# Will this change to a Trainium2 kernel pass its check?

The kernel runs 3 model parts in a row (gemma, jetmoe, whisper) on the 8 cores of one Trainium2 chip. It is written with Tile and Bass and kept as a source tree under src/, which a build step joins into one file. The check builds it, runs it in the instruction-level simulator with the race detector on, and compares the outputs with a reference. The source before the change passes.

## The change

~~~diff
--- a/src/jetmoe/fallback.py
+++ b/src/jetmoe/fallback.py
@@ -3,9 +3,9 @@
 from src.common.arena import Space
 from src.common.base import ACTF, ALU, AX, BF16, F32, I32, N_CORES, P, ts
 from src.common.constants import select
-from src.common.evacuate import scaled
+from src.common.evacuate import scaled_blocks
 from src.common.exchange import gather_over_cores, sum_over_cores
-from src.common.matmul import turn
+from src.common.matmul import accumulate, turn
 from src.common.norms import rsqrt_by_root, square_sum
 from src.common.plan import DENSE
 from src.jetmoe.config import (
@@ -41,11 +41,10 @@
 class Scratch:
     def __init__(self, k):
         tile = Space(k.program.arena, "dense", DENSE, {}).tile
-        self.w = tile("w", "w", [P, NF * 512])
+        self.w = tile("w", "w", [P, 3, D])
         self.x, self.h, self.junk = (tile("x", n, [P, D]) for n in ("x", "h", "junk"))
         self.act = tile("x", "act", [P, 2 * P], F32)
-        self.rows = tile("x", "rows", [P, 512], F32)
-        self.hid = tile("hid", "hid", [P, NF, P])
+        self.hid = tile("x", "hid", [P, P])
         self.hT = tile("hid", "hT", [P, ND, P])
         self.gates = tile("hid", "gates", [P, E])
         self.mine = tile("hid", "mine", [P, E], F32)
@@ -58,23 +57,24 @@
         (bass.ds(rank * REST + NEXT_D, REST), slice(FIRST, DSL)),
     )
 def gather_x(k):
-    move = partial(k.stream.aside, k.nc.gpsimd)
+    move, n = partial(k.stream.aside, k.nc.gpsimd), OWN + P * DSL // D
     x = k.nc.dram_tensor("dense_x", [T, D], BF16)
-    own, owned = k.nc.dram_tensor("dense_own", [OWN, D], BF16), k.nc.dram_tensor("dense_owned", [T - P, D], BF16)
-    ahead = k.nc.dram_tensor("dense_ahead", [P, DSL], BF16)
-    first = k.nc.dram_tensor("dense_first", [N_CORES * P, DSL], BF16)
-    move([(own[:, :], k.sx[OWN : 2 * OWN, :]), (ahead[:, :], k.x_ahead[:])])
-    gather_over_cores(k.tc, own[:, :], owned[:, :])
-    gather_over_cores(k.tc, ahead[:, :], first[:, :])
-    parts = first[:, :].rearrange("(r p) f -> p r f", r=N_CORES)
-    for lo, hi, at in ((0, NEXT_D, slice(0, FIRST)), (NEXT_D, D, slice(FIRST, DSL))):
-        move([(x[0:P, lo:hi].rearrange("p (r f) -> p r f", r=N_CORES), parts[:, :, at])])
-    rows = owned[:, :].rearrange("(r i b) d -> b r i d", r=N_CORES, b=OTHERS)
+    own, every = k.nc.dram_tensor("dense_own", [n, D], BF16), k.nc.dram_tensor("dense_every", [N_CORES * n, D], BF16)
+    def first_tile(rows):
+        return rows.rearrange("a (b f) -> (a b) f", f=DSL)
+    move([(own[0:OWN, :], k.sx[OWN : 2 * OWN, :]), (first_tile(own[OWN:n, :]), k.x_ahead[:])])
+    gather_over_cores(k.tc, own[:, :], every[:, :])
+    for r in range(N_CORES):
+        mine = first_tile(every[r * n + OWN : (r + 1) * n, :])
+        move([(x[0:P, every_at], mine[:, at]) for every_at, at in (
+            (ts(r, FIRST), slice(0, FIRST)), (slice(NEXT_D + r * REST, NEXT_D + (r + 1) * REST), slice(FIRST, DSL))
+        )])
+    rows = every[:, :].rearrange("(r n) d -> r n d", r=N_CORES)[:, 0:OWN, :].rearrange("r (i b) d -> b r i d", b=OTHERS)
     for b in range(OTHERS):
         move([(x[ts(b + 1, P), :].rearrange("(r i) d -> r i d", r=N_CORES), rows[b])])
     return x
 def normalize(k, s, x_rows, tokens):
-    nc, dve = k.nc, k.nc.vector
+    nc, dve, half = k.nc, k.nc.vector, ND // 2
     k.stream.aside(nc.gpsimd, [(s.x[:], x_rows), (s.gates[:], k.ins["gates"][tokens, :])])
     dve.tensor_tensor(s.mine[:], s.gates[:], k.is_mine[:], ALU.mult)
     dve.tensor_reduce(s.weight[:], s.mine[:], AX.X, ALU.add)
@@ -82,47 +82,37 @@
     dve.memset(s.eps[:], EPS)
     rsqrt_by_root(nc, s.rstd[:], s.std[:], s.ssq[:], 1.0 / D, s.eps[:])
     dve.tensor_scalar(s.h[:], s.x[:], s.rstd[:], None, ALU.mult)
-    with k.tc.For_i(0, ND, 1) as j:
-        turned, one = s.ps[0][:].bitcast(BF16)[:, 0:P], bass.ds(j, 1)
-        block = s.h[:].rearrange("p (q j) -> p j q", j=ND)[:, one, :].rearrange("p o q -> p (o q)")
-        turn(nc, [turned], [block], k.const.ident)
-        scaled(nc, "vector", s.hT[:, one, :].rearrange("p o t -> p (o t)"), turned, k.gT[:, one])
-def add_product(k, ps, lhsT, rhs):
-    k.nc.tensor.matmul(ps, lhsT, rhs, start=False, stop=True, skip_group_check=True)
-def row_of(ap, n):
-    return ap[:, bass.ds(n, 1), :].rearrange("p o c -> p (o c)")
-def project(k, s):
-    nc, n, weights = k.nc, 2, []
-    places = {(m, i): s.ps[2 + 2 * m + i][:, 0:P] for m in range(2) for i in range(n)}
-    with k.tc.For_i(0, NF // n, 1) as f:
+    blocks = s.h[:].rearrange("p (q j) -> p j q", j=ND)
+    for n in range(2):
+        turned = s.ps[n][:].bitcast(BF16).rearrange("p (j t) -> p j t", j=half)
+        turn(nc, [turned[:, j, :] for j in range(half)], [blocks[:, n * half + j, :] for j in range(half)], k.const.ident)
+        scaled_blocks(nc, "vector", s.hT[:, ts(n, half), :], turned, k.gT[:, ts(n, half)])
+def project(k, s, part, tokens):
+    nc, n = k.nc, D // 512
+    rows = [s.ps[4 + c] for c in range(n)]
+    for ps in rows:
+        nc.vector.memset(ps[:], 0.0)
+    with k.tc.For_i(0, NF, 1) as f:
+        move = partial(k.stream.aside, nc.gpsimd)
         for m, name in enumerate(("w_gate", "w_up")):
             v = k.ins[name][:, :, :].rearrange("o (p j) f -> p (o j) f", p=P)
-            weights.append(s.w[:, ts(m, ND * n * P)].rearrange("p (j f) -> p j f", j=ND))
-            k.stream.aside(nc.gpsimd, [(weights[m], v[:, :, bass.ds(f * (n * P), n * P)])])
-        for ps in places.values():
-            nc.vector.memset(ps, 0.0)
-        with k.tc.For_i(0, ND, 1) as j:
-            for (m, i), ps in places.items():
-                add_product(k, ps, row_of(weights[m], j)[:, ts(i, P)], row_of(s.hT[:], j))
-        for i in range(n):
-            nc.scalar.activation(s.act[:, ts(i, P)], places[0, i], ACTF.Silu)
-            nc.vector.tensor_tensor(row_of(s.hid[:], f * n + i), places[1, i], s.act[:, ts(i, P)], ALU.mult)
-def project_down(k, s, part, tokens):
-    nc, n = k.nc, 512
-    with k.tc.For_i(0, D // n, 1) as c:
-        cols = bass.ds(c * n, n)
-        v = k.ins["w_down"][:, :, :].rearrange("o (fb p) d -> p (o fb) d", p=P)
-        w = s.w[:].rearrange("p (f d) -> p f d", f=NF)
-        k.stream.aside(nc.gpsimd, [(w, v[:, :, cols])])
-        ps = s.ps[6][:]
-        nc.vector.memset(ps, 0.0)
-        with k.tc.For_i(0, NF, 1) as f:
-            add_product(k, ps, row_of(s.hid[:], f), row_of(w, f))
-        nc.vector.tensor_scalar(s.rows[:], ps, s.weight[:], None, ALU.mult)
-        k.stream.aside(nc.gpsimd, [(part[tokens, cols], s.rows[:])])
+            w = s.w[:, m, :].rearrange("p (j f) -> p j f", j=ND)
+            move([(w, v[:, :, bass.ds(f * P, P)])])
+            accumulate(nc, s.ps[2 + m][:, 0:P], [(w[:, j, :], s.hT[:, j, :]) for j in range(ND)])
+        move([(s.w[:, 2, :], k.ins["w_down"][:, bass.ds(f * P, P), :].rearrange("o p d -> p (o d)"))])
+        nc.scalar.activation(s.act[:, 0:P], s.ps[2][:, 0:P], ACTF.Silu)
+        nc.vector.tensor_tensor(s.hid[:], s.ps[3][:, 0:P], s.act[:, 0:P], ALU.mult)
+        for c, ps in enumerate(rows):
+            nc.tensor.matmul(
+                ps[:], s.hid[:], s.w[:, 2, ts(c, 512)], start=False, stop=True, skip_group_check=True
+            )
+    out = s.w[:, 0:2, :].rearrange("p m d -> p (m d)").bitcast(F32)
+    for c, ps in enumerate(rows):
+        nc.vector.tensor_scalar(out[:, ts(c, 512)], ps[:], s.weight[:], None, ALU.mult)
+    k.stream.aside(nc.gpsimd, [(part[tokens, :], out)])
 def add_shared(k, s, part, rank, move):
     dve = k.nc.vector
-    own = s.w[0:OWN, 0 : 2 * D].bitcast(F32)
+    own = s.w[0:OWN, 0:2, :].rearrange("p m d -> p (m d)").bitcast(F32)
     rows = [(own[ts(b, ROWS)], part[bass.ds(rank * ROWS + (b + 1) * P, ROWS), :]) for b in range(OTHERS)]
     by_tile = s.x[0:OWN, :]
     move([*rows, *((by_tile[ts(b, ROWS)], k.sx[OWN + b : 2 * OWN : OTHERS, :]) for b in range(OTHERS))])
@@ -147,15 +137,14 @@
     with tc.For_i(0, TB, 1) as b:
         tokens = bass.ds(b * P, P)
         normalize(k, s, x[tokens, :], tokens)
-        project(k, s)
-        project_down(k, s, part, tokens)
+        project(k, s, part, tokens)
     rank = k.program.rank("gpsimd")
     add_shared(k, s, part, rank, move)
     sum_over_cores(tc, part[:, :], total[:, :])
     columns = s.act[:]
     move([(columns[:, mine], total[0:P, every]) for every, mine in own_ranges(rank)])
     dve.tensor_copy(k.x_ahead[:], columns)
-    own = s.w[0:OWN, 0 : 2 * D].bitcast(F32)
+    own = s.w[0:OWN, 0:2, :].rearrange("p m d -> p (m d)").bitcast(F32)
     move([(own[ts(b, ROWS)], total[bass.ds(rank * ROWS + (b + 1) * P, ROWS), :]) for b in range(OTHERS)])
     dve.tensor_copy(s.x[0:OWN, :], own)
     move([(k.sx[OWN + b : 2 * OWN : OTHERS, :], s.x[ts(b, ROWS), :]) for b in range(OTHERS)])
~~~

## Review

The diff rewrites the dense fallback in src/jetmoe/fallback.py: it moves hid into the region named x, reshapes w, and swaps add_product for accumulate and scaled for scaled_blocks. This first look, taken from the diff itself, asks how Scratch places its tiles and where the banks s.ps come from.

~~~text
$ cat -n src/jetmoe/fallback.py | sed -n '1,80p'
1	from functools import partial
2	import concourse.bass as bass
3	from src.common.arena import Space
4	from src.common.base import ACTF, ALU, AX, BF16, F32, I32, N_CORES, P, ts
5	from src.common.constants import select
6	from src.common.evacuate import scaled
7	from src.common.exchange import gather_over_cores, sum_over_cores
8	from src.common.matmul import turn
9	from src.common.norms import rsqrt_by_root, square_sum
10	from src.common.plan import DENSE
11	from src.jetmoe.config import (
12	    AHEAD, CAP, D, DSL, E, EPS, FIRST, N_BANKS, ND, NEXT_D, NF, OTHERS, OWN, REST, ROWS, T, TB, WIN,
13	)
14	def overflow_limits(k):
15	    pool, n = k.nc.gpsimd, N_CORES + 2
16	    k.groups = k.tile("keep", "groups", [P, 2, n])
17	    pool.memset(k.groups[:], 0.0)
18	    pool.tensor_tensor(
19	        k.groups[:, 0, 0:N_CORES], k.before[:, 1 : N_CORES + 1], k.before[:, 0:N_CORES], ALU.subtract
20	    )
21	    pool.memset(k.groups[:, 0, N_CORES : N_CORES + 1], 1.0)
22	    pool.memset(k.groups[:, 1, N_CORES:n], 1.0)
23	    k.limit = k.tile("keep", "limit", [n, 1], F32)
24	    pool.memset(k.limit[:], float(WIN))
25	    for row, most in ((N_CORES, CAP), (N_CORES + 1, AHEAD)):
26	        select(pool, k.limit[:], ALU.not_equal, float(most), -row, 1, 0)
27	def overflow_counts(k):
28	    nc, n = k.nc, N_CORES + 2
29	    over = k.tile("keep", "over", [n, E + 1], F32)
30	    nc.vector.tensor_scalar(over[:, 0:E], k.routing["counts"], k.limit[:], None, ALU.is_gt)
31	    nc.vector.tensor_reduce(over[:, E : E + 1], over[:, 0:E], AX.X, ALU.add)
32	    k.over = k.tile("keep", "over16", [n, 1])
33	    nc.vector.tensor_copy(k.over[:], over[:, E : E + 1])
34	def overflow_flag(k):
35	    nc, n = k.nc, N_CORES + 2
36	    place = k.bank(4, [1, 1])
37	    nc.tensor.matmul(place[:], k.over[:], k.const.ones[0:n, 0:1], start=True, stop=True)
38	    k.flag = k.tile("keep", "flag", [1, 1], I32)
39	    nc.vector.tensor_copy(k.flag[:], place[:])
40	    k.overflows = nc.values_load(k.flag[:], min_val=0, max_val=(N_CORES + 2) * E)
41	class Scratch:
42	    def __init__(self, k):
43	        tile = Space(k.program.arena, "dense", DENSE, {}).tile
44	        self.w = tile("w", "w", [P, NF * 512])
45	        self.x, self.h, self.junk = (tile("x", n, [P, D]) for n in ("x", "h", "junk"))
46	        self.act = tile("x", "act", [P, 2 * P], F32)
47	        self.rows = tile("x", "rows", [P, 512], F32)
48	        self.hid = tile("hid", "hid", [P, NF, P])
49	        self.hT = tile("hid", "hT", [P, ND, P])
50	        self.gates = tile("hid", "gates", [P, E])
51	        self.mine = tile("hid", "mine", [P, E], F32)
52	        self.ps = [k.bank(i, [P, 512]) for i in range(N_BANKS)]
53	        for n in ("weight", "ssq", "eps", "std", "rstd"):
54	            setattr(self, n, tile("hid", n, [P, 1], F32))
55	def own_ranges(rank):
56	    return (
57	        (bass.ds(rank * FIRST, FIRST), slice(0, FIRST)),
58	        (bass.ds(rank * REST + NEXT_D, REST), slice(FIRST, DSL)),
59	    )
60	def gather_x(k):
61	    move = partial(k.stream.aside, k.nc.gpsimd)
62	    x = k.nc.dram_tensor("dense_x", [T, D], BF16)
63	    own, owned = k.nc.dram_tensor("dense_own", [OWN, D], BF16), k.nc.dram_tensor("dense_owned", [T - P, D], BF16)
64	    ahead = k.nc.dram_tensor("dense_ahead", [P, DSL], BF16)
65	    first = k.nc.dram_tensor("dense_first", [N_CORES * P, DSL], BF16)
66	    move([(own[:, :], k.sx[OWN : 2 * OWN, :]), (ahead[:, :], k.x_ahead[:])])
67	    gather_over_cores(k.tc, own[:, :], owned[:, :])
68	    gather_over_cores(k.tc, ahead[:, :], first[:, :])
69	    parts = first[:, :].rearrange("(r p) f -> p r f", r=N_CORES)
70	    for lo, hi, at in ((0, NEXT_D, slice(0, FIRST)), (NEXT_D, D, slice(FIRST, DSL))):
71	        move([(x[0:P, lo:hi].rearrange("p (r f) -> p r f", r=N_CORES), parts[:, :, at])])
72	    rows = owned[:, :].rearrange("(r i b) d -> b r i d", r=N_CORES, b=OTHERS)
73	    for b in range(OTHERS):
74	        move([(x[ts(b + 1, P), :].rearrange("(r i) d -> r i d", r=N_CORES), rows[b])])
75	    return x
76	def normalize(k, s, x_rows, tokens):
77	    nc, dve = k.nc, k.nc.vector
78	    k.stream.aside(nc.gpsimd, [(s.x[:], x_rows), (s.gates[:], k.ins["gates"][tokens, :])])
79	    dve.tensor_tensor(s.mine[:], s.gates[:], k.is_mine[:], ALU.mult)
80	    dve.tensor_reduce(s.weight[:], s.mine[:], AX.X, ALU.add)
~~~

Scratch places its tiles through Space(k.program.arena, "dense", DENSE, {}) at line 43 and takes banks with k.bank at line 52; where those sit was not shown. The hazards are region overflow of x and w, shared bytes, and banks. This look, from those names, asks which lines define DENSE, the config sizes, k.bank, stream.aside and the helpers in the diff.

~~~text
$ grep -rnE 'DENSE\b|\b(N_BANKS|NF|ND|OWN|OTHERS|ROWS|REST|FIRST|NEXT_D|DSL|TB|T|D)\b.* = |def (bank|aside|scaled_blocks|scaled|accumulate|turn|gather_over_cores|sum_over_cores|rank|_?exchange|values_load)\b|fallback' src
src/jetmoe/config.py:2:T = 512
src/jetmoe/config.py:3:TB = T // P
src/jetmoe/config.py:4:D = 2048
src/jetmoe/config.py:5:NEXT_D = 1280
src/jetmoe/config.py:6:ND = D // P
src/jetmoe/config.py:9:NF = F // P
src/jetmoe/config.py:14:FIRST, REST = NEXT_D // N_CORES, (D - NEXT_D) // N_CORES
src/jetmoe/config.py:17:OTHERS = TB - 1
src/jetmoe/config.py:18:ROWS = P // N_CORES
src/jetmoe/config.py:19:OWN = OTHERS * ROWS
src/jetmoe/config.py:24:N_BANKS = 8
src/jetmoe/config.py:45:DSL = D // N_CORES
src/jetmoe/fallback.py:10:from src.common.plan import DENSE
src/jetmoe/fallback.py:43:        tile = Space(k.program.arena, "dense", DENSE, {}).tile
src/jetmoe/order.py:18:from src.jetmoe.fallback import overflow_counts, overflow_flag, overflow_limits, recompute_dense
src/jetmoe/order.py:116:def fallback(k):
src/whisper/cross_kv.py:16:    def bank():
src/whisper/cross_kv.py:79:            units[f"T{f}{n}"] = transpose(f, n)
src/whisper/config.py:2:T = 96
src/whisper/config.py:3:D = 1280
src/whisper/config.py:8:NF = 6
src/schedule.py:53:    jetmoe.fallback(j)
src/gemma/config.py:2:T = 512
src/gemma/config.py:4:D = 2304
src/common/evacuate.py:6:def scaled(nc, engine, out, src, scale):
src/common/evacuate.py:10:def scaled_blocks(nc, engine, out, src, columns):
src/common/arena.py:3:N_BANKS = 8
src/common/arena.py:19:    def bank(self, name, shape, dtype, bank):
src/common/arena.py:50:    def bank(self, role, shape, dtype=F32, turn=0):
src/common/stream.py:83:    def aside(self, queue, pieces):
src/common/plan.py:31:DENSE = {"w": (0, 24576), "hid": (110592, 11264), "x": (65728, 16384)}
src/common/plan.py:68:check_apart([WHISPER["x"], *WHISPER_LOADED], DENSE.values())
src/common/plan.py:69:check_apart([JETMOE[r] for r in ("mine0", "mine1")], [*DENSE.values(), *(WHISPER[r] for r in WHISPER)])
src/common/plan.py:70:check_apart([JETMOE[r] for r in ("x", "ws", "rows", "keep", "recv", "early", "hs_all")], DENSE.values())
src/common/matmul.py:3:def accumulate(nc, out, pairs, start=True, stop=True, raises=None, **how):
src/common/matmul.py:20:def turn(nc, outs, blocks, ident, raises=None):
src/common/exchange.py:133:def sum_over_cores(tc, part, total):
src/common/exchange.py:135:def gather_over_cores(tc, part, every):
src/common/program.py:14:    def rank(self, engine):
~~~

src/common/plan.py:31 gives DENSE regions w (0, 24576), hid and x (65728, 16384); the new x region carries x, h, junk, act, hid. The body of k.bank was not shown, only arena.py:19 and 50. This look, from that result, asks how Space and bank in src/common/arena.py place tiles.

~~~text
$ cat -n src/common/arena.py | sed -n '1,75p'
1	from src.common.base import BF16, BYTES, F32, product
2	SBUF_BYTES = 212992
3	N_BANKS = 8
4	BANK_BYTES = 2048
5	def rounded(n, to=32):
6	    return (n + to - 1) // to * to
7	def overlap(a, b):
8	    return a[0] < b[0] + b[1] and b[0] < a[0] + a[1]
9	def check_apart(one, other):
10	    shared = [(a, b) for a in one for b in other if overlap(a, b)]
11	    assert not shared, shared
12	class Arena:
13	    def __init__(self, sbuf, psum):
14	        self.sbuf, self.psum, self.count = sbuf, psum, 0
15	    def place(self, name, shape, dtype, at):
16	        size = product(shape[1:]) * BYTES[dtype]
17	        assert 0 <= at and at + size <= SBUF_BYTES and at % 32 == 0, (name, at, size)
18	        return self.sbuf.tile(list(shape), dtype, name=name, offset=at)
19	    def bank(self, name, shape, dtype, bank):
20	        size = product(shape[1:]) * BYTES[dtype]
21	        assert bank * BANK_BYTES + size <= N_BANKS * BANK_BYTES, (name, bank, size)
22	        self.count += 1
23	        return self.psum.tile(list(shape), dtype, name=f"{name}_{self.count}", offset=bank * BANK_BYTES)
24	class Space:
25	    def __init__(self, arena, layer, regions, banks):
26	        self.arena, self.layer, self.regions, self.banks = arena, layer, regions, banks
27	        ranges = sorted(regions.values())
28	        for n, one in enumerate(ranges):
29	            check_apart([one], ranges[n + 1 :])
30	        assert sum(ranges[-1]) <= SBUF_BYTES, (layer, ranges[-1])
31	        self.used = dict.fromkeys(regions, 0)
32	    def tile(self, region, name, shape, dtype=BF16, at=None):
33	        first, size = self.regions[region]
34	        need = rounded(product(shape[1:]) * BYTES[dtype])
35	        if at is None:
36	            at = self.used[region]
37	            self.used[region] += need
38	        assert at + need <= size, (self.layer, region, name, at, need, size)
39	        return self.arena.place(f"{self.layer}_{name}", shape, dtype, first + at)
40	    def lay(self, owner, region, dtype=BF16, **shapes):
41	        for name, shape in shapes.items():
42	            if isinstance(shape, tuple):
43	                tiles = [self.tile(region, f"{name}{i}", shape[1], dtype) for i in range(shape[0])]
44	            else:
45	                tiles = self.tile(region, name, shape, dtype)
46	            setattr(owner, name, tiles)
47	    def free(self, *regions):
48	        for region in regions:
49	            self.used[region] = 0
50	    def bank(self, role, shape, dtype=F32, turn=0):
51	        banks = role if isinstance(role, int) else self.banks[role]
52	        if not isinstance(banks, int):
53	            banks = banks[turn % len(banks)]
54	        return self.arena.bank(f"{self.layer}_{role}", shape, dtype, banks)
~~~

The grep placed the definition of aside at src/common/stream.py:83 and named no body. Every load and store in the changed loop passes through it. This look, from that line, asks which engine issues the moves and whether aside waits for completion.

~~~text
$ cat -n src/common/stream.py | sed -n '50,115p'
50	        while self.taken <= piece:
51	            self.ring.take(self.engine, self.first + self.taken)
52	            self.taken += 1
53	        slots = self.ring.slots
54	        return slots[(self.first + piece) % len(slots)][:, ts(at, P)]
55	    def used(self, n, instruction, *sems):
56	        piece = n // self.per_piece
57	        self.left[piece] -= 1
58	        self.signals.signal(instruction, *sems, *([] if self.left[piece] else [self.ring.freed]))
59	class Stream:
60	    def __init__(self, tc, sections):
61	        self.tc, self.nc, self.sections, self.turn = tc, tc.nc, sections, 0
62	    def load(self, name, loads, after=None, flight=SLOTS, **how):
63	        sync, landed = self.nc.sync, []
64	        with self.sections.counted(name, "load", SLOTS) as section:
65	            if after is not None:
66	                start_after(self.tc, section.marker, after)
67	            fed = [(ring, pieces) for ring, pieces in loads if isinstance(ring, Ring)]
68	            slots = fed and fed[0][0].next(sum(len(pieces) for _, pieces in fed))
69	            if slots:
70	                section.mark(sync.nop(), self._turn(), slots)
71	            for tiles, pieces in loads:
72	                for piece in pieces:
73	                    if isinstance(tiles, Ring):
74	                        tiles.issue(sync, *piece, **how)
75	                        continue
76	                    if len(landed) >= flight:
77	                        section.wait(sync, landed[-flight])
78	                    load = sync.dma_start(out=piece[0], in_=piece[1])
79	                    landed.append(section.mark(load, self._turn(), tiles, by=16))
80	    def _turn(self):
81	        n, self.turn = self.turn, (self.turn + 1) % SLOTS
82	        return n
83	    def aside(self, queue, pieces):
84	        for dst, src in pieces:
85	            queue.dma_start(out=dst, in_=src)
86	    def store(self, pieces, queue=None):
87	        for dst, src in pieces:
88	            (queue or self.nc.sync).dma_start(out=dst, in_=src)
89	    def behind(self, instruction, pieces):
90	        for n, (dst, src) in enumerate(pieces):
91	            load = self.nc.sync.dma_start(out=dst, in_=src)
92	            if n == 0:
93	                start_after(self.tc, load.ins, instruction)
94	    def one_by_one(self, pieces):
95	        return [lambda instruction, piece=piece: self.behind(instruction, [piece]) for piece in pieces]
~~~

The grep placed accumulate at src/common/matmul.py:3 and turn at line 20. The diff calls accumulate without keyword arguments where add_product had used skip_group_check on a cleared bank. This look, from those lines, asks which start and stop flags accumulate sets and how turn treats eight blocks written into one bank.

~~~text
$ cat -n src/common/matmul.py | sed -n '1,45p'
1	from src.common.base import BF16, P
2	from src.common.evacuate import copy
3	def accumulate(nc, out, pairs, start=True, stop=True, raises=None, **how):
4	    pairs = list(pairs)
5	    for n, (lhsT, rhs) in enumerate(pairs):
6	        last = nc.tensor.matmul(out, lhsT, rhs, start=start and n == 0, stop=stop and n == len(pairs) - 1, **how)
7	        if raises is not None:
8	            raises[0].signal(last, *(raises[1] if n == len(pairs) - 1 else ()))
9	    return last
10	def accumulate_in_parts(nc, out, pairs, cuts):
11	    pairs, last = list(pairs), None
12	    for n, (lhsT, rhs) in enumerate(pairs):
13	        if n in cuts:
14	            yield last
15	        last = nc.tensor.matmul(out, lhsT, rhs, start=n == 0, stop=n == len(pairs) - 1)
16	def multiply_used(nc, out, lhsT, rhs, register, whole, **how):
17	    if not whole:
18	        out, rhs = out.shape_from_register(register), rhs.shape_from_register(register)
19	    return nc.tensor.matmul(out, lhsT, rhs, skip_group_check=True, **how)
20	def turn(nc, outs, blocks, ident, raises=None):
21	    for n, (out, block) in enumerate(zip(outs, blocks)):
22	        rows = block.shape[0]
23	        last = nc.tensor.transpose(out, block, ident[0:rows, 0:rows])
24	        if raises is not None:
25	            raises[0].signal(last, *(raises[1] if n == len(outs) - 1 else ()))
26	    return last
27	def multiply_out(k, engine, out, role, pairs, turns=0):
28	    ps = k.bank(role, list(out.shape), turn=turns)
29	    last = accumulate(k.nc, ps[:], pairs)
30	    copy(k.nc, engine, out, ps[:])
31	    return last
32	def turn_out(k, engine, out, role, blocks, turns=0):
33	    ps = k.bank(role, list(out.shape), BF16, turn=turns)
34	    turn(k.nc, [ps[:, n, :] for n in range(len(blocks))], blocks, k.const.ident)
35	    copy(k.nc, engine, out, ps[:])
36	def spread_row(nc, out, row, const):
37	    return nc.tensor.matmul(out, const.ones[0:1, 0 : out.shape[0]], row, start=True, stop=True)
38	def make_zeros(k, region, columns=512):
39	    k.zeros = k.tile(region, "zeros", [P, columns])
40	    k.nc.vector.memset(k.zeros[:], 0.0)
41	def keep_warm(k, n, bank):
42	    columns = k.zeros.shape[1]
43	    ps = k.bank(bank, [P, columns])
44	    for _ in range(n):
45	        k.nc.tensor.matmul(ps[:], k.zeros[:, 0:P], k.zeros[:], start=True, stop=True)
~~~

Arena places tiles at fixed offsets (lines 18 and 23); x needs three 4096s, 1024 and 256, inside 16384. Moves are plain dma_start; accumulate sets start on the first and stop on the last pair. src/jetmoe/order.py:116 defines fallback. This look asks what runs before and after the dense branch.

~~~text
$ cat -n src/jetmoe/order.py | sed -n '62,140p'
62	        load_slots_in_use(k)
63	def tile_ahead(k, b, between=lambda: None):
64	    transpose_half(k, b, 0, "vector")
65	    between()
66	    transpose_half(k, b, 1, "scalar")
67	    gather_tile(k, b)
68	def last_tiles(k):
69	    sum_squares(k, 0)
70	    gather_tile(k, 2)
71	    transpose_half(k, 2, 0, "vector")
72	    transpose_half(k, 2, 1, "scalar")
73	    sum_squares(k, 1)
74	    norm_scales(k, 0)
75	    gather_tile(k, 3)
76	    for b in (2, 3):
77	        sum_squares(k, b)
78	    for h in range(2):
79	        transpose_half(k, 3, h, "vector")
80	    norm_scales(k, 1)
81	def connect(k, more):
82	    remote = [k.hs_all, k.s_ahead, *k.ahead_recv, *k.y_recv]
83	    remote = [k.sx[0:OWN, :], *(tile[:] for tile in remote), *more]
84	    k.ex = Exchange(k.net, remote, sends=2 + 2 + len(k.ahead_recv) + N_GROUPS + len(more), lanes=4)
85	def before_routed(k):
86	    shared_products(k, 0)
87	    hs = [shared_activate(k, 0)]
88	    shared_products(k, 1)
89	    slot_scales_prepare(k)
90	    slot_scales(k)
91	    hs.append(shared_activate(k, 1))
92	    evacuate_gathered(k, (ND - 1,))
93	    shared_products(k, 2)
94	    shared_turn(k, 0, hs[0])
95	    evacuate_gathered(k, range(0, 4))
96	    shared_turn(k, 1, hs[1])
97	    hs.append(shared_activate(k, 2))
98	    evacuate_gathered(k, range(4, BLOCKS_BEFORE))
99	    shared_products(k, 3)
100	    shared_turn(k, 2, hs[2])
101	def routed(k):
102	    p = k.pipe
103	    keep_own_rows(k)
104	    gate_section(k, p)
105	    sent = shared_gather_send(k)
106	    load_window_starts(k)
107	    up_start_section(k, p)
108	    for arrival in sent:
109	        k.ex.announce(arrival)
110	    up_section(k, p)
111	    k.ex.announce(send_shared(k))
112	    down_section(k, p)
113	def send_first(k):
114	    k.tc.mark_branch_hint_location("overflow", "LikelyTaken")
115	    k.ahead_sent = [send_ahead(k, 0, lane=False)]
116	def fallback(k):
117	    with k.tc.If(k.overflows > 0, preferred_fallthrough_block=True, label="overflow"):
118	        recompute_dense(k)
119	def handed(k, m, tokens):
120	    return turned_pairs(k, m, tokens)
121	def announce_ahead(k):
122	    k.ex.announce(k.ahead_sent[0])
123	def open_root(k):
124	    k.ex_root = Exchange(k.net, [k.y[:]], sends=N_GROUPS * (TB - 1) + 1, lanes=1, stream="root")
125	def others(k, background, bank):
126	    steps, rows = {}, {}
127	    def send_rest():
128	        background.settle()
129	        k.ahead_sent.append(send_ahead(k, 1, lane=True))
130	    def send(g):
131	        background.settle()
132	        rows[g] = send_rows(k, g)
133	    def send_shared_rows():
134	        rows["shared"] = shared_rows_exchange(k)
135	    def add(g):
136	        if g == 0:
137	            k.ex.announce(rows["shared"])
138	        k.ex.announce(rows[g])
139	        background.play(sum_rows(k, g, bank))
140	    def add_ahead():
~~~

src/jetmoe/order.py:116-118 shows recompute_dense inside tc.If(k.overflows > 0), with down_section and send_ahead called in other stages; the live tiles were not shown. The diff also uses banks 1 and 7, untouched by the old products. This look, from the name down_section, asks which banks src/jetmoe/down.py holds.

~~~text
$ cat -n src/jetmoe/down.py | sed -n '1,75p'
1	import concourse.bass as bass
2	from src.common.base import BF16, N_CORES, P, ts
3	from src.common.evacuate import copy
4	from src.common.matmul import multiply_used, turn
5	from src.common.plan import AHEAD_BANKS, CUT_BANKS, DOWN_BANKS
6	from src.jetmoe.config import (
7	    AHEAD, COMPLETE, CUT_TIME, DOWN, GROUPS, N_GROUPS, N_PIECES, NF, PER_BANK, SPENT_FROM, WIN,
8	)
9	from src.jetmoe.plan import bank_view, block_place
10	def down_place(blk):
11	    return next((b, blk - first) for b, (first, n) in enumerate(DOWN_BANKS) if first <= blk < first + n)
12	def down_matmul(k, w, fb, blk):
13	    b, slot = down_place(blk)
14	    return multiply_used(
15	        k.nc, block_place(k.ps[b], slot), w, k.hid[:, fb, :], k.shape_reg, whole=fb == 0,
16	        start=fb == 0 and slot == 0, stop=fb == NF - 1,
17	    )
18	def down_order(n):
19	    _, rows, col, cols = DOWN[n]
20	    groups = [GROUPS[g] for g in range(N_GROUPS) if COMPLETE[g] == n]
21	    spans = [range(first - col, first - col + count) for first, count in groups] or [range(cols)]
22	    return [(a, c) for span in spans for a in range(rows) for c in span]
23	def down_pieces(k, p, pieces, between=()):
24	    between, count = dict(between), 0
25	    seen = 0
26	    for n in pieces:
27	        row, _, col, cols = DOWN[n]
28	        piece = k.ring.take(k.nc.tensor, 2 * N_PIECES + n)
29	        order = down_order(n)
30	        ends = {sum(GROUPS[g]) - 1: p.full[g] for g in range(N_GROUPS - 1) if COMPLETE[g] == n}
31	        for a, c in order:
32	            fb, blk = row + a, col + c
33	            need = max(down_place(blk)[0], fb // PER_BANK) + 1
34	            if n <= COMPLETE[0] and need > seen:
35	                k.nc.tensor.wait_ge(p.upped, need)
36	                seen = need
37	            between.pop(count, lambda: None)()
38	            count += 1
39	            mm = down_matmul(k, piece[:, ts(a * cols + c, P)], fb, blk)
40	            sems = [ends[blk]] if fb == NF - 1 and blk in ends else []
41	            done = [p.spent] if n >= SPENT_FROM else [p.spent, k.ring.freed]
42	            p.signal(mm, *(sems + done * ((a, c) == order[-1])))
43	def cut_ahead(k, p, g, name):
44	    nc, b = k.nc, CUT_BANKS[g][name]
45	    at, n = DOWN_BANKS[b]
46	    getattr(nc, name).wait_ge(*((p.spent, len(DOWN)) if g == N_GROUPS - 1 else (p.full[g], 1)))
47	    last = copy(nc, name, k.ahead_cut[:, at : at + n, :], bank_view(k.ps[b], n, width=AHEAD))
48	    if g < len(AHEAD_BANKS):
49	        last.then_inc(p.ahead_cut[g], 1)
50	def turn_ahead(k, p, g):
51	    nc, (first, n) = k.nc, GROUPS[g]
52	    nc.tensor.wait_ge(p.ahead_cut[g], len(CUT_BANKS[g]))
53	    rows = k.ps[AHEAD_BANKS[g][0]][0:AHEAD, :].bitcast(BF16)
54	    blocks = [k.ahead_cut[:, first + a, :] for a in range(n)]
55	    turn(nc, [rows[:, ts(a, P)] for a in range(n)], blocks, k.const.ident, raises=(p, [p.ahead_turned]))
56	def copy_ahead(k, p, g, name):
57	    nc, (first, n), (b, engine) = k.nc, GROUPS[g], AHEAD_BANKS[g]
58	    if name == engine:
59	        getattr(nc, name).wait_ge(p.ahead_turned, g + 1)
60	        dst = k.ahead_send[0][:, first * P : (first + n) * P]
61	        copy(nc, name, dst, k.ps[b][0:AHEAD, :].bitcast(BF16)[:, 0 : n * P]).then_inc(p.ahead, 1)
62	def cut_windows(k, p, g, name):
63	    nc, b = k.nc, CUT_BANKS[g][name]
64	    at, n = DOWN_BANKS[b]
65	    for c in range(N_CORES):
66	        src = bank_view(k.ps[b], n)[:, :, bass.ds(k.start_of[c], WIN)].rearrange("p a (u r) -> p a u r", u=2)
67	        dst = k.yw[:, at : at + n, :, c, :]
68	        last = copy(nc, name, dst, src)
69	    last.then_inc(p.cut[g], 1)
70	def cut_done(k, p):
71	    done = {(p.cut[g], len(CUT_BANKS[g])): [k.ps[b] for b in CUT_BANKS[g].values()] for g in range(N_GROUPS)}
72	    done[p.cut[N_GROUPS - 1], len(CUT_BANKS[N_GROUPS - 1])] += [k.yw, k.ahead_cut, k.hid, k.const.ident]
73	    done[p.ahead, len(AHEAD_BANKS)] = [k.ahead_send[0], *(k.ps[b] for b, _ in AHEAD_BANKS)]
74	    for n in range(SPENT_FROM, len(DOWN)):
75	        done[p.spent, n + 1] = k.ring.holding(2 * N_PIECES + n, 2 * N_PIECES + n)
~~~

src/jetmoe/down.py:70-75 hands over k.ps banks, k.yw and ring slots by counts on p.cut, p.ahead and p.spent; which of them are banks 1 and 7 is not shown, and lines 42 and 74 release slots from SPENT_FROM by p.spent. This look, from self.sections in stream.py:64, asks how src/common/sections.py turns such counts into waits for later tiles.

~~~text
$ cat -n src/common/sections.py | sed -n '1,75p'
1	class Sections:
2	    def __init__(self, tc):
3	        self.tc, self.held = tc, {}
4	    def listed(self, kind, n):
5	        held = self.held.setdefault(kind, [])
6	        while len(held) < n:
7	            held.append(self.tc.alloc_semaphore(f"{kind}{len(held)}"))
8	        return held[:n]
9	    def counted(self, name, kind, n):
10	        return Section(self.tc, name, self.listed(kind, n))
11	    def timed(self, name, done):
12	        return self.tc.tile_critical(name=name, done={at: [tile[:] for tile in tiles] for at, tiles in done.items()})
13	class Signals:
14	    def __init__(self):
15	        self.owed = []
16	    def signal(self, instruction, *sems):
17	        queue = [*self.owed, *sems]
18	        if queue:
19	            instruction.then_inc(queue[0], 1)
20	        self.owed = queue[1:]
21	class Section:
22	    def __init__(self, tc, name, sems):
23	        self.tc, self.name, self.sems, self.done = tc, name, sems, {}
24	        self.count = [0] * len(sems)
25	    def __enter__(self):
26	        self.guard = self.tc.tile_critical(name=self.name, done=self.done)
27	        self.marker = self.guard.__enter__()
28	        return self
29	    def __exit__(self, *error):
30	        return self.guard.__exit__(*error)
31	    def mark(self, instruction, n, tiles=(), by=1):
32	        instruction.then_inc(self.sems[n], by)
33	        self.count[n] += by
34	        at = self.sems[n], self.count[n]
35	        self.done.setdefault(at, []).extend(tile[:] for tile in tiles)
36	        return at
37	    def wait(self, engine, *marks):
38	        for sem, value in marks:
39	            engine.wait_ge(sem, value)
~~~

src/common/sections.py:13-20 puts the first owed increment on each instruction and keeps the rest for the next; line 26 gives tile_critical the counts that release tiles. Which banks and bytes those are was not shown. This look, from DOWN_BANKS and DENSE at src/common/plan.py, asks who holds banks 1 and 7 and the DENSE bytes.

~~~text
$ cat -n src/common/plan.py | sed -n '1,72p'
1	from src.common.arena import check_apart
2	CONST = (210688, 1568)
3	GEMMA = {
4	    "h2": (0, 18432),
5	    "hid0": (18432, 18432),
6	    "hid1": (36864, 18432),
7	    "hid2": (55296, 18432),
8	    "hid3": (73728, 18432),
9	    "wo": (92160, 9216),
10	    "wr": (101376, 9216),
11	    "w0": (110592, 24576),
12	    "w1": (135168, 24576),
13	    "w2": (159744, 24576),
14	    "keep": (184320, 26368),
15	}
16	GEMMA_Y = (162176, 18432)
17	JETMOE = {
18	    "ring": (0, 90112),
19	    "hs_all": (90112, 11264),
20	    "mine1": (105472, 1024),
21	    "mine0": (159744, 1536),
22	    "xT": (110592, 16384),
23	    "recv": (126976, 8192),
24	    "rows": (135168, 8064),
25	    "ws": (143232, 11264),
26	    "early": (154496, 5248),
27	    "x": (162176, 18432),
28	    "late": (180608, 3712),
29	    "keep": (184320, 23808),
30	}
31	DENSE = {"w": (0, 24576), "hid": (110592, 11264), "x": (65728, 16384)}
32	WHISPER_LOADED = [(32768, 32960), (86208, 3904)]
33	WHISPER = {
34	    "remote": (0, 32768),
35	    "first": (32768, 57344),
36	    "memT": (90112, 15360),
37	    "late": (106496, 28672),
38	    "wide": (143232, 15744),
39	    "work": (180608, 22080),
40	    "x": (208128, 2560),
41	    "gain": (212256, 32),
42	}
43	WHISPER_EARLY = {"early": (110592, 16384)}
44	GEMMA_BANKS = {
45	    "xT": (0, 1, 6), "rot": 7, "k": 2, "v": 3, "q": (4, 5),
46	    "scores": 6, "turned": 1, "mix": 7,
47	    "gain": (2, 3), "y": (2, 3), "row_y": 1, "row_x": 1, "sum_y": 0, "sum_x": 6, "x1T": 0, "r2": 6,
48	    "w_gate": (4, 2), "w_up": (5, 3),
49	    "w_gate_piped": (0, 2, 4), "w_up_piped": (1, 3, 5),
50	    "y2": (6, 5), "row_z": (0, 0, 0, 1), "sum_z": (7, 2, 7, 0),
51	}
52	DOWN_BANKS = ((0, 3), (3, 3), (6, 3), (9, 1), (10, 3), (13, 3))
53	CUT_BANKS = ({"vector": 0, "scalar": 1}, {"vector": 2, "scalar": 3}, {"vector": 4, "scalar": 5})
54	AHEAD_BANKS = ((6, "vector"), (7, "scalar"))
55	WHISPER_BANKS = {
56	    "columns": 0, "qkv_rows": 1, "qkv_gb": (5, 7), "x_own": 6,
57	    "qk": 6, "v": 7, "qk_turned": 5, "qkc_turned": 7,
58	    "self_scores": (6, 5, 7), "self_P": 6, "self_mix": 5,
59	    "project": (5, 6), "gram": 7,
60	    "memT": (0, 1),
61	    "cq_rows": 0, "cq_gb": 5, "cq": 7, "cq_turned": 7, "cqc": 5,
62	    "scores": (0, 3), "P": (0, 1, 3, 4), "norm": 0, "mix": 2, "mix_c": 5,
63	    "up_gb": 4, "x2_turned": 7, "up": (0, 1, 2, 3, 4), "ln3": 6, "down": (7, 5, 0), "reduce": 4,
64	}
65	KV_BANKS = [2, 3, 4]
66	KV_BANKS_BESIDE_SCORES = [6, 7]
67	check_apart([JETMOE[r] for r in ("ws", "early", "late")], [GEMMA[r] for r in ("hid0", "h2", "wo")])
68	check_apart([WHISPER["x"], *WHISPER_LOADED], DENSE.values())
69	check_apart([JETMOE[r] for r in ("mine0", "mine1")], [*DENSE.values(), *(WHISPER[r] for r in WHISPER)])
70	check_apart([JETMOE[r] for r in ("x", "ws", "rows", "keep", "recv", "early", "hs_all")], DENSE.values())
71	check_apart([JETMOE["x"]], [WHISPER[r] for r in WHISPER])
72	check_apart([JETMOE[r] for r in ("x", "ws", "rows", "keep", "recv", "early")], WHISPER_EARLY.values())
~~~

src/common/plan.py:53-54 gives banks 0-5 to the cuts and 6-7 to AHEAD_BANKS; the down.py:71-73 counts name them all, with banks 1 and 7 included. The ring's slots were not shown. This look, from SPENT_FROM, scaled_blocks and gather_over_cores, asks which lines fix slot sizes, gT, collectives and the broadcasts.

~~~text
$ grep -rnE 'SPENT_FROM|N_PIECES =|N_SLOTS|SLOT[A-Z_]* =|Ring\(|collective_compute|over_cores|cut_done|k\.gT\b|columns\.|columns\[|^NF|^F =|^F,|x_ahead =|"x_ahead"|dram_tensor\("sx|k\.sx =' src
src/jetmoe/dispatch.py:24:    scaled_blocks(k.nc, engine, k.xT[:, js, ts(b, P)], place[:], k.gT[:, js])
src/jetmoe/dispatch.py:53:            k.hT[:, j, :], gather_place(k, j), k.gT[:, j : j + 1], k.slot_rstd[:], ALU.mult, ALU.mult
src/jetmoe/down.py:7:    AHEAD, COMPLETE, CUT_TIME, DOWN, GROUPS, N_GROUPS, N_PIECES, NF, PER_BANK, SPENT_FROM, WIN,
src/jetmoe/down.py:41:            done = [p.spent] if n >= SPENT_FROM else [p.spent, k.ring.freed]
src/jetmoe/down.py:70:def cut_done(k, p):
src/jetmoe/down.py:74:    for n in range(SPENT_FROM, len(DOWN)):
src/jetmoe/down.py:78:    with k.sections.timed("down", cut_done(k, p)):
src/jetmoe/config.py:8:F = 2816
src/jetmoe/config.py:9:NF = F // P
src/jetmoe/config.py:27:N_PIECES = ND * F // PIECE
src/jetmoe/config.py:39:SPENT_FROM = len(DOWN) - RING
src/jetmoe/fallback.py:7:from src.common.exchange import gather_over_cores, sum_over_cores
src/jetmoe/fallback.py:67:    gather_over_cores(k.tc, own[:, :], owned[:, :])
src/jetmoe/fallback.py:68:    gather_over_cores(k.tc, ahead[:, :], first[:, :])
src/jetmoe/fallback.py:89:        scaled(nc, "vector", s.hT[:, one, :].rearrange("p o t -> p (o t)"), turned, k.gT[:, one])
src/jetmoe/fallback.py:132:    moves = [(columns[:, mine], part[0:P, every]) for every, mine in own_ranges(rank)]
src/jetmoe/fallback.py:154:    sum_over_cores(tc, part[:, :], total[:, :])
src/jetmoe/fallback.py:156:    move([(columns[:, mine], total[0:P, every]) for every, mine in own_ranges(rank)])
src/jetmoe/route.py:7:    return columns.rearrange("p (b i) -> p i b", b=OTHERS)
src/jetmoe/route.py:37:    k.gT = k.tile("early", "gT", [P, ND], F32)
src/jetmoe/route.py:38:    nc.vector.tensor_copy(k.gT[:], k.gT16[:])
src/jetmoe/plan.py:30:    k.ring = Ring(k.tc, [k.tile("ring", f"ring{i}", [P, PIECE]) for i in range(RING)])
src/jetmoe/plan.py:39:    k.x_ahead = k.tile("keep", "x_ahead", [P, DSL], at=WEIGH_AT + 2 * UA * P)
src/jetmoe/routed.py:69:    used = [k.hsT, k.hs_last, k.sg_last, k.rstd, k.const.ident, *k.ring.slots, k.sg, k.hT, k.gT, k.slot_rstd, *k.ps]
src/whisper/config.py:8:NF = 6
src/common/evacuate.py:12:        scale = columns.rearrange("p (n o) -> p n o", o=1).to_broadcast(list(src.shape))
src/common/evacuate.py:15:        last = nc.scalar.mul(out[:, n, :], src[:, n, :], columns[:, n : n + 1])
src/common/stream.py:3:SLOTS = 24
src/common/exchange.py:133:def sum_over_cores(tc, part, total):
src/common/exchange.py:135:def gather_over_cores(tc, part, every):
~~~

src/jetmoe/config.py:39 sets SPENT_FROM to len(DOWN) - RING, so down.py:74-75 names the last RING pieces, and evacuate.py:12 broadcasts gT as dispatch.py:24 does. The exact slot bytes were not shown. This look, from fallback.py:132-156, asks in which order recompute_dense uses s.w, s.act and part around the changed lines.

~~~text
$ cat -n src/jetmoe/fallback.py | sed -n '80,159p'
80	    dve.tensor_reduce(s.weight[:], s.mine[:], AX.X, ALU.add)
81	    square_sum(nc, s.junk[:], s.x[:], s.ssq[:])
82	    dve.memset(s.eps[:], EPS)
83	    rsqrt_by_root(nc, s.rstd[:], s.std[:], s.ssq[:], 1.0 / D, s.eps[:])
84	    dve.tensor_scalar(s.h[:], s.x[:], s.rstd[:], None, ALU.mult)
85	    with k.tc.For_i(0, ND, 1) as j:
86	        turned, one = s.ps[0][:].bitcast(BF16)[:, 0:P], bass.ds(j, 1)
87	        block = s.h[:].rearrange("p (q j) -> p j q", j=ND)[:, one, :].rearrange("p o q -> p (o q)")
88	        turn(nc, [turned], [block], k.const.ident)
89	        scaled(nc, "vector", s.hT[:, one, :].rearrange("p o t -> p (o t)"), turned, k.gT[:, one])
90	def add_product(k, ps, lhsT, rhs):
91	    k.nc.tensor.matmul(ps, lhsT, rhs, start=False, stop=True, skip_group_check=True)
92	def row_of(ap, n):
93	    return ap[:, bass.ds(n, 1), :].rearrange("p o c -> p (o c)")
94	def project(k, s):
95	    nc, n, weights = k.nc, 2, []
96	    places = {(m, i): s.ps[2 + 2 * m + i][:, 0:P] for m in range(2) for i in range(n)}
97	    with k.tc.For_i(0, NF // n, 1) as f:
98	        for m, name in enumerate(("w_gate", "w_up")):
99	            v = k.ins[name][:, :, :].rearrange("o (p j) f -> p (o j) f", p=P)
100	            weights.append(s.w[:, ts(m, ND * n * P)].rearrange("p (j f) -> p j f", j=ND))
101	            k.stream.aside(nc.gpsimd, [(weights[m], v[:, :, bass.ds(f * (n * P), n * P)])])
102	        for ps in places.values():
103	            nc.vector.memset(ps, 0.0)
104	        with k.tc.For_i(0, ND, 1) as j:
105	            for (m, i), ps in places.items():
106	                add_product(k, ps, row_of(weights[m], j)[:, ts(i, P)], row_of(s.hT[:], j))
107	        for i in range(n):
108	            nc.scalar.activation(s.act[:, ts(i, P)], places[0, i], ACTF.Silu)
109	            nc.vector.tensor_tensor(row_of(s.hid[:], f * n + i), places[1, i], s.act[:, ts(i, P)], ALU.mult)
110	def project_down(k, s, part, tokens):
111	    nc, n = k.nc, 512
112	    with k.tc.For_i(0, D // n, 1) as c:
113	        cols = bass.ds(c * n, n)
114	        v = k.ins["w_down"][:, :, :].rearrange("o (fb p) d -> p (o fb) d", p=P)
115	        w = s.w[:].rearrange("p (f d) -> p f d", f=NF)
116	        k.stream.aside(nc.gpsimd, [(w, v[:, :, cols])])
117	        ps = s.ps[6][:]
118	        nc.vector.memset(ps, 0.0)
119	        with k.tc.For_i(0, NF, 1) as f:
120	            add_product(k, ps, row_of(s.hid[:], f), row_of(w, f))
121	        nc.vector.tensor_scalar(s.rows[:], ps, s.weight[:], None, ALU.mult)
122	        k.stream.aside(nc.gpsimd, [(part[tokens, cols], s.rows[:])])
123	def add_shared(k, s, part, rank, move):
124	    dve = k.nc.vector
125	    own = s.w[0:OWN, 0 : 2 * D].bitcast(F32)
126	    rows = [(own[ts(b, ROWS)], part[bass.ds(rank * ROWS + (b + 1) * P, ROWS), :]) for b in range(OTHERS)]
127	    by_tile = s.x[0:OWN, :]
128	    move([*rows, *((by_tile[ts(b, ROWS)], k.sx[OWN + b : 2 * OWN : OTHERS, :]) for b in range(OTHERS))])
129	    dve.tensor_tensor(own, own, by_tile, ALU.add)
130	    move([(place, mine) for mine, place in rows])
131	    columns = s.act[:]
132	    moves = [(columns[:, mine], part[0:P, every]) for every, mine in own_ranges(rank)]
133	    move(moves)
134	    dve.tensor_tensor(columns, columns, k.x_ahead[:], ALU.add)
135	    move([(place, mine) for mine, place in moves])
136	    for b in range(TB):
137	        place = part[ts(b, P), bass.ds(rank * DSL, DSL)]
138	        move([(columns, place)])
139	        dve.tensor_tensor(columns, columns, k.s_send[:, b, :], ALU.add)
140	        move([(place, columns)])
141	def recompute_dense(k):
142	    nc, tc = k.nc, k.tc
143	    part = nc.dram_tensor("dense_part", [T, D], F32)
144	    total = nc.dram_tensor("dense_total", [T, D], F32)
145	    x = gather_x(k)
146	    s, dve, move = Scratch(k), nc.vector, partial(k.stream.aside, nc.gpsimd)
147	    with tc.For_i(0, TB, 1) as b:
148	        tokens = bass.ds(b * P, P)
149	        normalize(k, s, x[tokens, :], tokens)
150	        project(k, s)
151	        project_down(k, s, part, tokens)
152	    rank = k.program.rank("gpsimd")
153	    add_shared(k, s, part, rank, move)
154	    sum_over_cores(tc, part[:, :], total[:, :])
155	    columns = s.act[:]
156	    move([(columns[:, mine], total[0:P, every]) for every, mine in own_ranges(rank)])
157	    dve.tensor_copy(k.x_ahead[:], columns)
158	    own = s.w[0:OWN, 0 : 2 * D].bitcast(F32)
159	    move([(own[ts(b, ROWS)], total[bass.ds(rank * ROWS + (b + 1) * P, ROWS), :]) for b in range(OTHERS)])
~~~

Lines 147-159 keep the order normalize, project, add_shared, sum_over_cores, and old lines 118-121 already cleared a bank, accumulated across a loop and read it afterwards. This look, from src/common/exchange.py:133-135, asks whether any name or semaphore of gather_over_cores depends on the number of gathers.

~~~text
$ cat -n src/common/exchange.py | sed -n '100,145p'
100	                how = {} if lane is None else {"local_sem": lane}
101	                self.cc.remote_dma_fused([self._transfer(to, mask, pieces(rank), arrived)], **how)
102	            if not rank and wait:
103	                self._wait_at_root(arrived, own, mask, buffers)
104	        self._close()
105	        if not wait:
106	            self.at_root.append((arrived, own))
107	    def _wait_at_root(self, arrived, own, mask, buffers):
108	        increments = self.peers.root_increments + own * mask.bit_count()
109	        self.cc.wait_inc(arrived, increments, acquire=list(buffers))
110	    def root_arrived(self, buffers):
111	        for arm, rank in self.peers.arms():
112	            mask = self.peers.reach(arm, 0)[1]
113	            sent = [s for s, (_, own) in zip(self.to_root, self.at_root) if rank or own]
114	            for lane in {id(lane): lane for lane, _ in sent}.values():
115	                sources = [sources for other, sources in sent if other is lane]
116	                count = len(sources) * mask.bit_count()
117	                self.cc.wait_inc(lane, count, acquire_for_writing=sum(sources, []), block_collective=True)
118	            for arrived, own in () if rank else self.at_root:
119	                self._wait_at_root(arrived, own, mask, buffers)
120	        self.at_root, self.to_root = [], []
121	    def _settle_oldest(self):
122	        lane, count, sources = self.unread.pop(0)
123	        self.cc.wait_inc(lane, count, acquire_for_writing=sources, block_collective=True)
124	    def release(self, tile):
125	        while any(src.tensor.name == tile[:].tensor.name for u in self.unread for src in u[2]):
126	            self._settle_oldest()
127	    def settle(self):
128	        if self.tally and self.unread:
129	            sources = [src for u in self.unread for src in u[2]]
130	            self.unread = [(self.unread[0][0], sum(u[1] for u in self.unread), sources)]
131	        while self.unread:
132	            self._settle_oldest()
133	def sum_over_cores(tc, part, total):
134	    collective(tc, "AllReduce", ALU.add, ALL, ins=[part], outs=[total])
135	def gather_over_cores(tc, part, every):
136	    collective(tc, "AllGather", ALU.bypass, ALL, ins=[part], outs=[every])
~~~

src/common/exchange.py:133-136 shows that gather_over_cores forwards part and every to one AllGather collective, with no name or count per call; rank order inside it was not shown and is likely unchanged from the old row view. The question now is whether the changed kernel passes.

## Verdict

1. The change merges two gathers into one, fuses up and down projection in one loop, moves hid into x, shrinks w and newly uses banks 1 and 7.
2. Bytes: arena.py:32-39 packs regions. w needs 3*2048*2 = 12288 of 24576. x needs 3*4096 + 1024 + 256 = 13568 of 16384; hid occupies former rows bytes. The new ranges lie within the old ones (NF = 22). Closed.
3. Ring bytes below w and x: config.py:39 and down.py:74-75 release the last RING pieces by p.spent. The owed increments at sections.py:16-20 only come later than the matmul they stand for. Closed on the release side.
4. Banks: plan.py:53-54 covers 0 to 7 and down.py:71-73 releases each. Later users of banks 1 and 7 were not opened. Likely safe.
5. Accumulation: banks 4 to 7 are cleared per token tile, then accumulate with start=False, as line 118 to 121 did. Banks 2 and 3 restart through matmul.py:6. The weights of one f fit both products.
6. Gather: 48 + 128*256/2048 = 64 rows per core; the slices at r*64 + 48 and the view by i and b match the old layout. exchange.py:135-136 forwards part and every unchanged.
7. Heaviest risk: w reused as weights, then as F32 output. Tile's ordering of that across the loop was not read, so it stays open, likely ordered since old w was also rewritten per iteration.

Forecast: passes.

## The check

~~~text
tile_stack_gemma_jetmoe_whisper.py: 52 modules, 3328 lines
Relative error of output 0 in the simulator: 7.891e-03
Relative error of output 1 in the simulator: 8.938e-03
Relative error of output 2 in the simulator: 9.926e-03
1 passed
~~~

## What the pass rests on

The check printed one pass, so the forecast held; it did not show whether the branch on k.overflows ran. A patch inside that branch may stay invisible if it is skipped. This look, from CAP, WIN and AHEAD imported at fallback.py:12 and from k.overflows, asks where those limits, RING and PIECE are set and who else uses the flag.

~~~text
$ grep -rnE '^(CAP|WIN|AHEAD|E|RING|PIECE|UA|TOP|K|N_GROUPS)\b|, *(CAP|WIN|AHEAD|RING)\b.*=|overflow|jetmoe\.[a-z_]+\(j|def holding|def take|freed' src
src/jetmoe/down.py:41:            done = [p.spent] if n >= SPENT_FROM else [p.spent, k.ring.freed]
src/jetmoe/down.py:66:        src = bank_view(k.ps[b], n)[:, :, bass.ds(k.start_of[c], WIN)].rearrange("p a (u r) -> p a u r", u=2)
src/jetmoe/config.py:7:E = 8
src/jetmoe/config.py:15:AHEAD = 64
src/jetmoe/config.py:16:UA = AHEAD // 16
src/jetmoe/config.py:20:CAP = 168
src/jetmoe/config.py:21:WIN = 32
src/jetmoe/config.py:26:PIECE = 2 * UNIT
src/jetmoe/config.py:29:RING = 11
src/jetmoe/config.py:33:N_GROUPS = len(GROUPS)
src/jetmoe/fallback.py:14:def overflow_limits(k):
src/jetmoe/fallback.py:27:def overflow_counts(k):
src/jetmoe/fallback.py:34:def overflow_flag(k):
src/jetmoe/fallback.py:40:    k.overflows = nc.values_load(k.flag[:], min_val=0, max_val=(N_CORES + 2) * E)
src/jetmoe/route.py:18:    pool.iota(index[:], pattern=[[1, CAP]], base=1, channel_multiplier=0)
src/jetmoe/shared.py:54:def take_shared_rows(k, p):
src/jetmoe/order.py:18:from src.jetmoe.fallback import overflow_counts, overflow_flag, overflow_limits, recompute_dense
src/jetmoe/order.py:48:        overflow_limits(k)
src/jetmoe/order.py:53:        overflow_counts(k)
src/jetmoe/order.py:60:        overflow_flag(k)
src/jetmoe/order.py:114:    k.tc.mark_branch_hint_location("overflow", "LikelyTaken")
src/jetmoe/order.py:117:    with k.tc.If(k.overflows > 0, preferred_fallthrough_block=True, label="overflow"):
src/jetmoe/plan.py:24:    lay("rows", hT=[P, ND, CAP], hsT=[P, 2, T], hs_last=[P, FSL])
src/jetmoe/plan.py:32:    k.ahead_cut = k.tile("rows", "ahead_cut", [P, ND, AHEAD], at=at)
src/jetmoe/routed.py:38:    freed_by_act = {(0, PER_BANK * b): lambda b=b: wait(p.gated, b + 1) for b in range(N_BANKS)}
src/jetmoe/routed.py:39:    p.up.run([(j, f) for j in range(UP_START) for f in range(NF)], freed_by_act)
src/whisper/order.py:47:def take_input(k, exchange, summands, announce):
src/schedule.py:14:        jetmoe.before_routed(j)
src/schedule.py:15:        jetmoe.routed(j)
src/schedule.py:21:        whisper.cross_output(w, stores=lambda: jetmoe.collected(j))
src/schedule.py:25:    jetmoe.begin(j)
src/schedule.py:27:    jetmoe.route(j, 0)
src/schedule.py:29:    jetmoe.prefetch(j, after=g.hidden_sent)
src/schedule.py:30:    jetmoe.receive(j, gemma.handed(g))
src/schedule.py:34:            jetmoe.load_routed(j, 1)
src/schedule.py:36:            jetmoe.route(j, t)
src/schedule.py:38:    jetmoe.tile_ahead(j, 0, between=lambda: run(tail, 1))
src/schedule.py:39:    jetmoe.tile_ahead(j, 1)
src/schedule.py:41:    jetmoe.load_routed(j, 2, after=g.last_sum)
src/schedule.py:42:    jetmoe.last_tiles(j)
(55 lines in all)
~~~

src/jetmoe/config.py:20-21 shows limits CAP 168 and WIN 32, and src/jetmoe/order.py:114 marks the branch LikelyTaken; whether the body ran was not shown. A guard that the build itself decides is needed. This look, from tile_critical at sections.py:26 and the sbuf.tile call at arena.py:18, asks where lib/concourse/tile.py defines tile_critical, offset, overlap and done.

~~~text
$ grep -rnE 'def tile_critical|done[:=]|[Oo]verlap|waiting for tile slot|waiting for (slot|release)|releases? (of )?(a |the |its )?tile|offset: ' lib/concourse/tile.py
(library or docs, not printed)
~~~

The last lines pointed to lib/concourse/tile.py and did not show offset or tile_critical. This look, from arena.py:18 where offset is passed to a pool, asks in which library file a tile with an offset waits for an older tile on the same bytes, and where tile_critical is.

~~~text
$ grep -rnE 'def tile_critical|def tile\(|tile slot|offset.*(share|alias|bytes|release|reuse)|(share|reuse|alias).*offset|done.*(release|tile)' lib/concourse
(library or docs, not printed)
~~~

The grep pointed to lib/concourse/tile_rust.pyi at 111, 220 and 849 for the stubs of tile and tile_critical, and to lib/concourse/tile.py at 1581. It did not show the waiting rule. This look asks what lib/concourse/tile_rust.pyi says from line 95 on about a tile placed on bytes of an older tile.

~~~text
$ cat -n lib/concourse/tile_rust.pyi | sed -n '95,172p'
(library or docs, not printed)
~~~

Those stub lines list offset as an argument of tile and do not state the waiting rule. This look, from Scratch taking tiles with offsets at fallback.py:43 and arena.py:18, asks what docs/ says of tiles at an explicit offset, of shared bytes, of slots and of deadlock.

~~~text
$ grep -rnE 'offset=|waiting for tile slot|explicit offset|share (the same )?(bytes|memory|addresses)|[Dd]eadlock|overlapping tile|slot.*release|released? (when|after|once|at)' docs
(library or docs, not printed)
~~~

The docs page on Tile, 02-tile.md lines 48 and 61-65, says that tiles at explicit offsets may overlap, that a first write is then held back until each tile written before on those bytes has been used for the last time, and that an instruction reading one and writing another on shared bytes cannot be compiled. The question now is whether hid's own bytes behind act are what the fused loop needs.

In the fused loop one vector tensor_tensor reads s.act and writes s.hid. Scratch puts x, h and junk first, each 2048*2 = 4096 bytes, so act starts at byte 12288 of region x and hid, placed after it, has bytes of its own. With hid placed at 6*D = 12288, the first write to hid waits for the users of act to finish, and one of these users is that same instruction. It should wait for itself, and Tile's scheduler should find the cycle at the build.

~~~diff
--- a/src/jetmoe/fallback.py
+++ b/src/jetmoe/fallback.py
@@ -44,7 +44,7 @@
         self.w = tile("w", "w", [P, 3, D])
         self.x, self.h, self.junk = (tile("x", n, [P, D]) for n in ("x", "h", "junk"))
         self.act = tile("x", "act", [P, 2 * P], F32)
-        self.hid = tile("x", "hid", [P, P])
+        self.hid = tile("x", "hid", [P, P], at=6 * D)
         self.hT = tile("hid", "hT", [P, ND, P])
         self.gates = tile("hid", "gates", [P, E])
         self.mine = tile("hid", "mine", [P, E], F32)
~~~

Likely a deadlock: the build should stop in Tile's scheduler with a message on a tile slot or release for dense_hid and dense_act, before the 8 cores run.

~~~text
tile_stack_gemma_jetmoe_whisper.py: 52 modules, 3328 lines
E   concourse.bass_interp.DeadlockException: Deadlock detected!
E   Tile dense_hid_7393 (needed by I-7501, InstTensorTensor from src/jetmoe/fallback.py:104) is waiting for a slot of tag 'offset=78016 bytes=256 bufs=1 align_bytes=32' of pool 'sbuf' (bufs=1); live tiles on the bytes of that tag's free slots: dense_act_7392.
E   If tiles on the same bytes must be live at the same time, give one of them other bytes, for example with offset= or a larger ring window.
Core 0 deadlocked waiting for tile slot dense_hid_7393 (space=SB, bytes=32768, tag=Some("offset=78016 bytes=256 bufs=1 align_bytes=32_sbuf_95")) in I-7501
(cores stuck: [0]; every core's waits and its program are in check.log)
1 failed
~~~

## Why

In the fused loop of src/jetmoe/fallback.py one vector tensor_tensor reads dense_act and writes dense_hid. Scratch places hid behind act in region x, so the two tiles share no byte, and the changed kernel passed. With only hid moved, to 6*D, where act starts (offset 78016), the build stopped in Tile's scheduler: dense_hid, needed by the InstTensorTensor from line 104, waited for a slot on whose bytes dense_act was live. The runs do not show whether the overflow branch was executed, and they do not isolate the merged gather, the PSUM accumulation or the reuse of w. To carry away: the multiply that reads act and writes hid built with hid on bytes apart from act, and deadlocked in the scheduler with hid on act's bytes.

Read before the verdict: src/jetmoe/fallback.py:1-80, src/common/arena.py:1-75, src/common/stream.py:50-115, src/common/matmul.py:1-45, src/jetmoe/order.py:62-140, src/jetmoe/down.py:1-75, src/common/sections.py:1-75, src/common/plan.py:1-72, src/jetmoe/fallback.py:80-159, src/common/exchange.py:100-145.
